# Will this change to a Trainium2 kernel pass its check?

The kernel runs 3 model parts in a row (pe, gru, lumina) on the 8 cores of one Trainium2 chip. It is written with Tile and Bass and kept as a source tree under src/, which a build step joins into one file. The check builds it, runs it in the instruction-level simulator with the race detector on, and compares the outputs with a reference. The source before the change passes.

## The change

~~~diff
--- a/src/common/lanes.py
+++ b/src/common/lanes.py
@@ -1,12 +1,13 @@
 from contextlib import contextmanager
-ENGINES = ("tensor", "vector", "scalar", "gpsimd")
+ENGINES = ("tensor", "vector", "scalar", "gpsimd", "sync")
 class Lanes:
     def __init__(self, kit, name):
         self.kit, self.name = kit, name
-        self.sems = {e: kit.tc.alloc_semaphore(f"{name}_{e}") for e in ENGINES}
+        self.sems = {e: kit.tc.alloc_semaphore(f"{name}_{e}") for e in ENGINES[:4]}
         self.count = dict.fromkeys(ENGINES, 0)
         self.seen = {(a, b): 0 for a in ENGINES for b in ENGINES}
         self.last, self.unmarked = {}, {e: set() for e in ENGINES}
+        self.extra = []
     @contextmanager
     def section(self):
         done = {}
@@ -15,6 +16,8 @@
             for tensor, marks in self.last.items():
                 for engine, n in marks.items():
                     done.setdefault((self.sems[engine], n), []).append(self.kit.arena.placed[tensor][:])
+            for key, tile in self.extra:
+                done.setdefault(key, []).append(tile[:])
             assert not any(self.unmarked.values()), f"unmarked at the end: {self.unmarked}"
     def _waits(self, engine, after):
         need = {}
@@ -52,6 +55,10 @@
     def pool(self, method, *args, after=(), mark=True, **kwargs):
         after = [*after, ("gpsimd", self.count["gpsimd"])]
         return self._emit("gpsimd", method, after, mark, (), args, kwargs)
+    def sp(self, method, *args, after=(), **kwargs):
+        for other, n in self._waits("sync", after):
+            self.kit.nc.sync.wait_ge(self.sems[other], n)
+        return getattr(self.kit.nc.sync, method)(*args, **kwargs)
     def group(self, out, pairs, after=(), **kwargs):
         pairs = list(pairs)
         for i, (lhsT, rhs) in enumerate(pairs):
--- a/src/common/stream.py
+++ b/src/common/stream.py
@@ -16,6 +16,15 @@
         with self.kit.tc.tile_critical(name=f"load{self.n}", done={(sem, 16): [tile[:]] for sem in sems}):
             for sem, (out, src) in zip(sems, pieces):
                 queue.dma_start(out=out, in_=src).then_inc(sem, 16)
+    def load_in(self, L, items, after):
+        n = 0
+        for tile, parts in items:
+            for part in parts:
+                for out, src in _pieces(*part):
+                    sem = self.ring[n]
+                    n += 1
+                    L.sp("dma_start", out=out, in_=src, after=after).then_inc(sem, 16)
+                    L.extra.append(((sem, 16), tile))
 def _pieces(out, src):
     if len(out.shape) < 3:
         return [(out, src)]
--- a/src/lumina/front.py
+++ b/src/lumina/front.py
@@ -3,7 +3,7 @@
 from src.common.warm import warm
 from src.gru import outputs as gru_outputs
 from src.gru.config import SEQ
-from src.lumina import attention, heads
+from src.lumina import attention, heads, load, modulate
 from src.lumina.config import DH, HEADS, KD, KX, OWN, SPLIT, T, TT
 class Front:
     def __init__(self, kit):
@@ -26,10 +26,13 @@
     kit.exchange.gather(lu.nall[:], kit.gru.n[:].rearrange("p k t -> p (k t)"), "R p c -> S p R c", hold=True)
 def run(kit):
     f = Front(kit)
+    gains, late = modulate.gains(f.L), load.late_weights(kit)
     with f.L.section():
         tail = gru_outputs.other_steps(f.L, kit, [f.psum[:, 3], f.psum[:, 4]])
         warm(f.L, f.psum[:, 5], kit.lumina.wqkv[:, 0, 0:512], 6)
+        gains()
         heads.shape_input(f)
+        kit.stream.load_in(f.L, late, [f.ready[0]])
         heads.project(f)
         heads.rotate_and_root(f)
         heads.norm_and_turn(f)
--- a/src/lumina/modulate.py
+++ b/src/lumina/modulate.py
@@ -1,33 +1,44 @@
-from src.common.matmul import accumulate
 from src.common.names import ACTF, ALU, BF, F32, P
 from src.lumina.config import KD, MOD_TILES, MODS
-def silu_of_condition(kit):
-    nc, lu, arena = kit.nc, kit.lumina, kit.arena
-    lu.cols.turn(nc, arena.bank("lu_modbank", [P, 1024], BF), kit.const.ident)
-    cond = lu.cols.cols_of("cond")
-    work = arena.tile("lu_silu", [P, 3, KD], F32)
-    a, b, s = (work[:, i, :] for i in range(3))
-    nc.vector.tensor_scalar_min(a, cond, 0.0)
-    nc.vector.tensor_scalar_max(b, cond, 0.0)
-    nc.scalar.activation(out=a, in_=a, func=ACTF.Exp)
-    nc.scalar.activation(out=b, in_=b, func=ACTF.Exp, scale=-1.0)
-    nc.vector.tensor_tensor(out=b, in0=a, in1=b, op=ALU.add)
-    nc.vector.reciprocal(b, b)
-    nc.vector.tensor_tensor(out=s, in0=a, in1=b, op=ALU.mult)
-    lu.silu = arena.tile("lu_silub", [P, KD], BF)
-    nc.vector.tensor_tensor(out=lu.silu[:], in0=s, in1=cond, op=ALU.mult)
-def modulate(kit):
-    nc, lu, arena = kit.nc, kit.lumina, kit.arena
-    bank = arena.bank("lu_modbank", [P, MOD_TILES], F32)
-    for m in range(MOD_TILES):
-        accumulate(kit, bank[:, m : m + 1], ((lu.wmod[:, k, P * m : P * m + P], lu.silu[:, k : k + 1]) for k in range(KD)))
-    own = arena.tile("lu_modown", [P, MOD_TILES], F32)
-    nc.vector.tensor_tensor(out=own[:], in0=bank[:], in1=lu.cols.cols_of("b_mod"), op=ALU.add)
-    lu.mods = arena.tile("lu_mods", [P, 8, MOD_TILES], F32)
-    kit.exchange.gather(lu.mods[:], own[:], "R p m -> S p R m")
-    lu.more = arena.tile("lu_more", [P, 2, KD], F32)
-    for i, m in enumerate((1, 4)):
-        nc.vector.tensor_scalar_add(lu.more[:, i, :], mod(kit, m), 1.0)
+class Modulation:
+    def __init__(self, kit, L):
+        arena = kit.arena
+        self.kit, self.L, self.m = kit, L, 0
+        self.work = arena.tile("lu_silu", [P, 3, KD], F32)
+        self.silu = arena.tile("lu_silub", [P, KD], BF)
+        self.own = arena.tile("lu_modown", [P, MOD_TILES], F32)
+    def silu_of_condition(self, bank, after):
+        L, cols = self.L, self.kit.lumina.cols
+        turned = L.turn(bank[:, : cols.n], cols.rows[:], after=after, mark=True)
+        read = L.dve("tensor_copy", out=cols.cols[:], in_=bank[:, : cols.n], after=[turned])
+        cond = cols.cols_of("cond")
+        a, b, s = (self.work[:, i, :] for i in range(3))
+        low = L.dve("tensor_scalar_min", a, cond, 0.0, after=[read])
+        high = L.dve("tensor_scalar_max", b, cond, 0.0)
+        low = L.act("activation", out=a, in_=a, func=ACTF.Exp, after=[low])
+        high = L.act("activation", out=b, in_=b, func=ACTF.Exp, scale=-1.0, after=[high])
+        mark = L.dve("tensor_tensor", out=b, in0=a, in1=b, op=ALU.add, after=[low, high])
+        mark = L.dve("reciprocal", b, b, after=[mark])
+        mark = L.dve("tensor_tensor", out=s, in0=a, in1=b, op=ALU.mult, after=[mark])
+        self.ready = L.dve("tensor_tensor", out=self.silu[:], in0=s, in1=cond, op=ALU.mult, after=[mark])
+        return read
+    def piece(self, bank, n, after):
+        w = self.kit.lumina.wmod
+        for m in range(self.m, self.m + n):
+            pairs = [(w[:, k, P * m : P * m + P], self.silu[:, k : k + 1]) for k in range(KD)]
+            self.mark = self.L.group(bank[:, m : m + 1], pairs, after=[self.ready, *after])
+        self.m += n
+    def finish(self, bank):
+        assert self.m == MOD_TILES
+        return self.L.dve("tensor_tensor", out=self.own[:], in0=bank, in1=self.kit.lumina.cols.cols_of("b_mod"), op=ALU.add, after=[self.mark])
+    def gather(self):
+        lu = self.kit.lumina
+        lu.mods = self.kit.arena.tile("lu_mods", [P, 8, MOD_TILES], F32)
+        self.kit.exchange.gather(lu.mods[:], self.own[:], "R p m -> S p R m")
+def gains(L):
+    lu = L.kit.lumina
+    lu.more = L.kit.arena.tile("lu_more", [P, 2, KD], F32)
+    return lambda: [L.dve("tensor_scalar_add", lu.more[:, i, :], mod(L.kit, m), 1.0) for i, m in enumerate((1, 4))]
 def mod(kit, m):
     assert 0 <= m < MODS
     return kit.lumina.mods[:].rearrange("p r i -> p (r i)")[:, KD * m : KD * m + KD]
--- a/src/lumina/plan.py
+++ b/src/lumina/plan.py
@@ -2,7 +2,7 @@
 from src.common.lay import lay, lay_banks
 from src.lumina.config import D, DH, FF, HEADS, KD, KF, KX, MOD_TILES, OWN, QKV, T
 BUFS = [
-    *lay(54 * KB, ("lu_wmod", KD * MOD_TILES * 128 * 2, "setup", "lu_mod")),
+    *lay(54 * KB, ("lu_wmod", KD * MOD_TILES * 128 * 2, "setup", "pe_attn")),
     *lay(
         86 * KB,
         ("lu_wqkv", KD * QKV * 2, "gru_drive", "lu_qkv"),
@@ -19,7 +19,7 @@
         ("lu_yT", KD * OWN * 2, "lu_out", "lu_out"),
         ("lu_mix", 8 * 2 * OWN * 2, "lu_qkv", "lu_swap"),
     ),
-    *lay(22 * KB, ("lu_wgu", KD * 2 * FF * 2, "gru_steps", "lu_ffn")),
+    *lay(22 * KB, ("lu_wgu", KD * 2 * FF * 2, "lu_enter", "lu_ffn")),
     *lay(
         196 * KB,
         ("lu_nall", 8 * KX * OWN * 2, "gru_drive", "lu_qkv"),
@@ -63,7 +63,6 @@
     *lay(189 * KB + 512, ("lu_sums", KD * OWN * 4, "lu_out", "lu_out")),
 ]
 BANKS = [
-    *lay_banks(2, ("lu_modbank", 1, "lu_mod", "lu_mod")),
     *lay_banks(0, ("lu_front", 8, "lu_qkv", "lu_attn")),
     *lay_banks(0, ("lu_back", 4, "lu_oproj", "lu_spread")),
     *lay_banks(0, ("lu_mlp", 5, "lu_ffn", "lu_ffn"), ("lu_mlp2", 3, "lu_ffn", "lu_ffn")),
--- a/src/memory.py
+++ b/src/memory.py
@@ -3,7 +3,7 @@
 from src.lumina import plan as lumina_plan
 from src.pe import plan as pe_plan
 STAGES = (
-    "setup pe_norm pe_qkv pe_attn lu_mod pe_swap pe_oproj pe_up pe_down pe_out gru_drive gru_steps gru_out "
+    "setup pe_norm pe_qkv pe_attn pe_swap pe_oproj pe_up pe_down pe_out gru_drive gru_steps gru_out "
     "lu_enter lu_qkv lu_attn lu_swap lu_oproj lu_spread lu_ffn lu_reduce lu_out"
 ).split()
 CONSTANTS = lay(
@@ -22,13 +22,13 @@
     ("pe_low", 2 * 8, "pe_norm", "pe_attn"),
     ("pe_inv", 2 * 16, "pe_norm", "pe_attn"),
     ("pe_bias", 3 * 4, "pe_norm", "pe_attn"),
-    ("lu_rows", 256, "setup", "lu_mod"),
-    ("lu_cols", 21 * 4, "setup", "lu_mod"),
-    ("lu_silu", 3 * 12 * 4, "setup", "lu_mod"),
-    ("lu_silub", 12 * 2, "setup", "lu_mod"),
-    ("lu_modown", 9 * 4, "lu_mod", "pe_swap"),
+    ("lu_rows", 256, "setup", "pe_attn"),
+    ("lu_cols", 21 * 4, "setup", "pe_attn"),
+    ("lu_silu", 3 * 12 * 4, "setup", "pe_attn"),
+    ("lu_silub", 12 * 2, "setup", "pe_attn"),
+    ("lu_modown", 9 * 4, "setup", "pe_swap"),
     ("lu_mods", 72 * 4, "setup", "lu_out"),
-    ("lu_more", 24 * 4, "lu_mod", "lu_out"),
+    ("lu_more", 24 * 4, "lu_enter", "lu_out"),
     ("lu_root", 2 * 24, "lu_qkv", "lu_qkv"),
     ("lu_trig", 2 * 2 * 32 * 2, "setup", "gru_steps"),
     ("lu_gains", 2 * 64 * 2, "setup", "gru_steps"),
--- a/src/pe/ffn.py
+++ b/src/pe/ffn.py
@@ -1,18 +1,31 @@
 from src.common.names import ACTF, ALU, P
 from src.pe.config import FF, KD, KF
+FIRST = 6
 def up(b):
     L, pe = b.L, b.kit.pe
     b.gelu = []
     part = FF // 4
     scaled = L.dve("tensor_tensor", out=pe.bias_down[:], in0=pe.cols.cols_of("b_down"), in1=pe.cols.cols_of("ls_m"), op=ALU.mult)
-    for m in range(KF):
+    slots = [b.banks.take() for _ in range(FIRST)]
+    for k in range(KD):
+        for m, (slot, bank, free) in enumerate(slots):
+            w, at = pe.wup[P * m // part], P * m % part
+            flags = dict(start=k == 0, stop=k == KD - 1, after=[b.h2_ready[k], *free], mark=k == KD - 1)
+            mark = L.pe("matmul", bank, lhsT=w[:, k, at : at + P], rhs=b.h2[:, k, :], **flags)
+            if k == KD - 1:
+                _gelu(b, m, slot, bank, mark)
+    for m in range(FIRST, KF):
         w, at = pe.wup[P * m // part], P * m % part
         slot, bank, free = b.banks.take()
-        mark = L.group(bank, ((w[:, k, at : at + P], b.h2[:, k, :]) for k in range(KD)), after=[*b.h2_ready, *free])
-        b.gelu.append(L.act("activation", out=b.hid[:, m], in_=bank, func=ACTF.Gelu_apprx_tanh, bias=pe.cols.col("b_up", m), after=[mark]))
-        b.banks.give(slot, b.gelu[-1])
-        if m < KD:
-            b.shifted = L.dve("tensor_scalar", out=pe.x1[:, m], in0=pe.x1[:, m], scalar1=pe.bias_down[:, m : m + 1], scalar2=None, op0=ALU.add, after=[scaled])
+        mark = L.group(bank, ((w[:, k, at : at + P], b.h2[:, k, :]) for k in range(KD)), after=free)
+        _gelu(b, m, slot, bank, mark)
+        if m - FIRST < KD:
+            x1 = pe.x1[:, m - FIRST]
+            b.shifted = L.dve("tensor_scalar", out=x1, in0=x1, scalar1=pe.bias_down[:, m - FIRST : m - FIRST + 1], scalar2=None, op0=ALU.add, after=[scaled])
+def _gelu(b, m, slot, bank, mark):
+    bias = b.kit.pe.cols.col("b_up", m)
+    b.gelu.append(b.L.act("activation", out=b.hid[:, m], in_=bank, func=ACTF.Gelu_apprx_tanh, bias=bias, after=[mark]))
+    b.banks.give(slot, b.gelu[-1])
 def down(b):
     L, pe = b.L, b.kit.pe
     part = KF // 8
--- a/src/pe/finish.py
+++ b/src/pe/finish.py
@@ -17,14 +17,13 @@
         self.free = [self.L.dve("tensor_copy", out=out, in_=self.bank[:HALF, :512], after=[mark])]
 def send(kit):
     pe = kit.pe
-    out = kit.outs[0][:, :].rearrange("(t s j) f -> s t j f", s=8, j=SPAN)
-    for t in range(TILES):
-        half, at = divmod(t * SPAN, HALF)
-        kit.nc.sync.dma_start(out=out[0, t], in_=pe.ytok[at : at + SPAN, half])
     pe.sent = ToRank0(kit, "pe", [2, HALF, D], "a p f -> p a f")
     pe.sent.send(pe.ytok[:])
 def store(kit):
     out = kit.outs[0][:, :].rearrange("(t s j) f -> s t j f", s=8, j=SPAN)
+    for t in range(TILES):
+        half, at = divmod(t * SPAN, HALF)
+        kit.nc.gpsimd.dma_start(out=out[0, t], in_=kit.pe.ytok[at : at + SPAN, half])
     def write(queue, parts):
         rows = parts.rearrange("s a (t j) f -> s (a t) j f", j=SPAN)
         for t in range(TILES):
--- a/src/pe/front.py
+++ b/src/pe/front.py
@@ -1,10 +1,12 @@
 from src.common.lanes import Lanes, Ring
 from src.common.names import BF, F32, P
+from src.lumina.modulate import Modulation
 from src.pe import attention, norm, qkv
 from src.pe.config import CHUNKS, D, HEADS, KD, SPAN, T, TILES
 UNITS = attention.UNITS
 EARLY = 1
 AHEAD = ((4, 3, 3, 3, 3), (3, 3, 3, 2, 2), (3, 3, 3, 2, 2), (2, 2, 1, 1, 1), (1, 1, 1, 1, 1), (0,) * 5)
+MOD_UNITS = (1, 2, 3)
 class Front:
     def __init__(self, kit):
         arena, pe = kit.arena, kit.pe
@@ -29,6 +31,8 @@
         self.smax = Ring([self.psum[:, 6], self.psum[:, 7]])
         self.free = {bank: [] for bank in range(8)}
         self.stats, self.evac = {}, {}
+        self.mod = Modulation(kit, self.L)
+        self.modbank = self.psum[:, 4, 300:309]
         self.projected, self.ready = {}, {}
         self.reduced, self.joined, self.row, self.exp, self.mixed, self.divided = {}, {}, {}, {}, {}, {}
     def bf16(self, bank):
@@ -45,11 +49,13 @@
         qkv.fold_norm(f)
         qkv.fill_rows(f)
         qkv.trig_tables(f)
+        f.free[4] = [f.mod.silu_of_condition(f.bf16(4), f.free[4])]
         todo = _maxima(f)
         _project(f, 0, turn=(2, 3, 4, 5), stats=(4, 5))
         _project(f, 1, turn=(6, 7, 8, 9), stats=(6, 7, 8, 9))
         _project(f, 2, todo=todo)
         _attend(f, todo)
+    return f.mod
 def _project(f, c, turn=(), todo=None, stats=()):
     turn = list(turn)
     for t in stats[::2]:
@@ -103,10 +109,14 @@
                 next(todo)
             if pair == 1 and u > 1 and u % HEADS:
                 attention.store(f, u - 2)
+            if u in MOD_UNITS and pair == 0:
+                f.mod.piece(f.modbank, 3, f.free[4])
             if u and pair >= 1:
                 attention.mix(f, u - 1, pair - 1)
         if u:
             attention.divide(f, u - 1)
+        if u == MOD_UNITS[-1]:
+            f.free[4] = [f.mod.finish(f.modbank)]
     for i in range(attention.unit(last)[4]):
         attention.mix(f, last, i)
     attention.divide(f, last)
--- a/src/pe/outproj.py
+++ b/src/pe/outproj.py
@@ -26,17 +26,11 @@
 def second_norm(b):
     L, pe = b.L, b.kit.pe
     centered, root = b.norm.center(2)
+    rstd = b.norm.rstd(1)
     b.h2_ready = []
-    half = KD // 2
-    gained = [L.dve("tensor_scalar_mul", b.c[:, k], b.c[:, k], pe.cols.col("g_m", k), after=[*centered, b.norm.squared]) for k in range(KD)]
-    for i in range(2):
-        here = slice(half * i, half * i + half)
-        mark = L.dve("tensor_tensor", out=b.c[:, here], in0=b.c[:, here], in1=b.norm.rstd(half), op=ALU.mult, after=[root, *gained])
-        for k in range(half * i, half * i + half):
-            bias = pe.cols.col("b_m", k)
-            if k % 4:
-                done = L.act("activation", out=b.h2[:, k], in_=b.c[:, k], func=ACTF.Identity, bias=bias, after=[mark])
-            else:
-                done = L.dve("tensor_scalar_add", b.h2[:, k], b.c[:, k], bias, after=[mark])
-            b.h2_ready.append(done)
+    for k in range(KD):
+        gain, bias = pe.cols.col("g_m", k), pe.cols.col("b_m", k)
+        c = b.c[:, k]
+        mark = L.dve("scalar_tensor_tensor", out=c, in0=c, scalar=gain, in1=rstd[:, 0], op0=ALU.mult, op1=ALU.mult, after=[root, *centered, b.norm.squared])
+        b.h2_ready.append(L.act("activation", out=b.h2[:, k], in_=c, func=ACTF.Identity, bias=bias, after=[mark]))
 
--- a/src/schedule.py
+++ b/src/schedule.py
@@ -7,7 +7,6 @@
 from src.lumina import front as lu_front
 from src.lumina import load as lu_load
 from src.lumina import mlp as lu_mlp
-from src.lumina import modulate as lu_modulate
 from src.lumina import rope as lu_rope
 from src.pe import back as pe_back
 from src.pe import finish as pe_finish
@@ -29,15 +28,15 @@
     lu_load.small_loads(kit)
     kit.stream.load(lu_load.mod_weights(kit))
     kit.stream.load(pe_load.early_weights(kit))
-    pe_front.run(kit)
+    mod = pe_front.run(kit)
     kit.stream.load(pe_load.own_rows(kit, pid))
     kit.stream.load(pe_load.late_weights(kit))
     pe_outproj.swap(kit)
     pe_norm.own_residual(kit)
     gru_load.small_loads(kit)
     gru_drive.first_state(kit)
-    lu_modulate.silu_of_condition(kit)
-    lu_modulate.modulate(kit)
+    mod.gather()
+    kit.tc.no_sync_barrier()
     lu_load.trig_loads(kit)
     lu_rope.tables(kit)
     kit.stream.load(pe_load.up_weights(kit, "pe_wup2", 2))
@@ -47,7 +46,6 @@
     kit.stream.load(lu_load.early_weights(kit), depth=4)
     gru_run.run(kit)
     pe_finish.send(kit)
-    kit.stream.load(lu_load.late_weights(kit), depth=4)
 def lumina_layer(kit):
     lu_front.gather(kit)
     kit.tc.no_sync_barrier()
~~~

## Review

The change moves modulation into the attention section, puts the late weight loads, issued on sync, inside a lanes section, and rewrites the up projection. What do the lanes sections do for waits, marks and ends?

~~~text
$ cat -n src/common/lanes.py | sed -n '1,80p'
1	from contextlib import contextmanager
2	ENGINES = ("tensor", "vector", "scalar", "gpsimd")
3	class Lanes:
4	    def __init__(self, kit, name):
5	        self.kit, self.name = kit, name
6	        self.sems = {e: kit.tc.alloc_semaphore(f"{name}_{e}") for e in ENGINES}
7	        self.count = dict.fromkeys(ENGINES, 0)
8	        self.seen = {(a, b): 0 for a in ENGINES for b in ENGINES}
9	        self.last, self.unmarked = {}, {e: set() for e in ENGINES}
10	    @contextmanager
11	    def section(self):
12	        done = {}
13	        with self.kit.tc.tile_critical(name=self.name, done=done):
14	            yield self
15	            for tensor, marks in self.last.items():
16	                for engine, n in marks.items():
17	                    done.setdefault((self.sems[engine], n), []).append(self.kit.arena.placed[tensor][:])
18	            assert not any(self.unmarked.values()), f"unmarked at the end: {self.unmarked}"
19	    def _waits(self, engine, after):
20	        need = {}
21	        for other, n in after:
22	            if n > self.seen[engine, other]:
23	                need[other] = max(n, need.get(other, 0))
24	        for other, n in need.items():
25	            self.seen[engine, other] = n
26	        return list(need.items())
27	    def _emit(self, engine, method, after, mark, operands, args, kwargs):
28	        waits = self._waits(engine, after)
29	        issuer = getattr(self.kit.nc, engine)
30	        attach = 0 if engine == "tensor" else 1
31	        for other, n in waits[attach:]:
32	            issuer.wait_ge(self.sems[other], n)
33	        ins = getattr(issuer, method)(*args, **kwargs)
34	        for other, n in waits[:attach]:
35	            ins.wait_op(self.sems[other], n, "sem-ge")
36	        names = self.unmarked[engine]
37	        names.update(ap.tensor.name for ap in (*args, *kwargs.values(), *operands) if hasattr(ap, "tensor"))
38	        if not mark:
39	            return None
40	        ins.then_inc(self.sems[engine], 1)
41	        self.count[engine] += 1
42	        for name in names:
43	            self.last.setdefault(name, {})[engine] = self.count[engine]
44	        names.clear()
45	        return (engine, self.count[engine])
46	    def pe(self, method, *args, after=(), mark=False, **kwargs):
47	        return self._emit("tensor", method, after, mark, (), args, kwargs)
48	    def dve(self, method, *args, after=(), mark=True, **kwargs):
49	        return self._emit("vector", method, after, mark, (), args, kwargs)
50	    def act(self, method, *args, after=(), mark=True, **kwargs):
51	        return self._emit("scalar", method, after, mark, (), args, kwargs)
52	    def pool(self, method, *args, after=(), mark=True, **kwargs):
53	        after = [*after, ("gpsimd", self.count["gpsimd"])]
54	        return self._emit("gpsimd", method, after, mark, (), args, kwargs)
55	    def group(self, out, pairs, after=(), **kwargs):
56	        pairs = list(pairs)
57	        for i, (lhsT, rhs) in enumerate(pairs):
58	            last = i == len(pairs) - 1
59	            mark = self.pe("matmul", out, lhsT=lhsT, rhs=rhs, start=i == 0, stop=last, after=after if i == 0 else (), mark=last, **kwargs)
60	        return mark
61	    def turn(self, out, in_, after=(), mark=False):
62	        rows, base = in_.shape[0], in_.base_partition()
63	        ident = self.kit.const.ident[base : base + rows, base : base + rows]
64	        return self.pe("transpose", out=out, in_=in_, identity=ident, after=after, mark=mark)
65	class Ring:
66	    def __init__(self, bufs, free=None):
67	        self.bufs = bufs
68	        self.free = free or [[] for _ in bufs]
69	        self.at = -1
70	    def take(self):
71	        self.at = (self.at + 1) % len(self.bufs)
72	        return self.at, self.bufs[self.at], self.free[self.at]
73	    def give(self, at, *marks):
74	        self.free[at] = list(marks)
~~~

The lines of src/pe/front.py that the change touches are unread. Which banks does the attention use?

~~~text
$ cat -n src/pe/front.py | sed -n '1,80p'
1	from src.common.lanes import Lanes, Ring
2	from src.common.names import BF, F32, P
3	from src.pe import attention, norm, qkv
4	from src.pe.config import CHUNKS, D, HEADS, KD, SPAN, T, TILES
5	UNITS = attention.UNITS
6	EARLY = 1
7	AHEAD = ((4, 3, 3, 3, 3), (3, 3, 3, 2, 2), (3, 3, 3, 2, 2), (2, 2, 1, 1, 1), (1, 1, 1, 1, 1), (0,) * 5)
8	class Front:
9	    def __init__(self, kit):
10	        arena, pe = kit.arena, kit.pe
11	        self.kit, self.L = kit, Lanes(kit, "front")
12	        self.psum = arena.bank("pe_front", [P, 8, 512], F32)
13	        self.work = arena.tile("pe_stats", [P, TILES, 16], F32)
14	        nrm = arena.tile("pe_nrm", [P, 4, D], BF)
15	        self.nrm = Ring([nrm[:, i] for i in range(4)])
16	        self.hT = arena.tile("pe_hT", [P, KD, T], BF)
17	        self.raw = arena.tile("pe_raw", [P, 2, T], BF)
18	        turned = arena.tile("pe_turned", [P, 2, 2, 512], BF)
19	        self.turned = Ring([turned[:, i] for i in range(2)])
20	        self.bias = arena.tile("pe_bias", [P, 3], F32)
21	        self.cos, self.sin = arena.tile("pe_cos", [P, T], BF), arena.tile("pe_sin", [P, T], BF)
22	        self.pT = arena.tile("pe_pT", [P, 2, TILES, 512], BF)
23	        self.mixn = arena.tile("pe_mixn", [P, 2, 4, P], BF)
24	        self.small = arena.tile("pe_small", [P, 2, 4, 4], F32)
25	        self.low = arena.tile("pe_low", [P, 2, 4], BF)
26	        self.inverse = arena.tile("pe_inv", [P, 2, 4], F32)
27	        pe.mixT = arena.tile("pe_mixT", [P, 8, TILES, SPAN], BF)
28	        self.turn = Ring([self.bf16(0), self.bf16(1)])
29	        self.smax = Ring([self.psum[:, 6], self.psum[:, 7]])
30	        self.free = {bank: [] for bank in range(8)}
31	        self.stats, self.evac = {}, {}
32	        self.projected, self.ready = {}, {}
33	        self.reduced, self.joined, self.row, self.exp, self.mixed, self.divided = {}, {}, {}, {}, {}, {}
34	    def bf16(self, bank):
35	        return self.psum[:, bank].bitcast(BF)
36	def run(kit):
37	    f = Front(kit)
38	    qkv.head_tiles(f)
39	    with f.L.section():
40	        f.L.act("preload_act_table_set", "natural_log_exp_and_others", mark=False)
41	        norm.rows(f, (0, 1))
42	        norm.turn(f, 0)
43	        norm.turn(f, 1)
44	        norm.rows(f, (2, 3))
45	        qkv.fold_norm(f)
46	        qkv.fill_rows(f)
47	        qkv.trig_tables(f)
48	        todo = _maxima(f)
49	        _project(f, 0, turn=(2, 3, 4, 5), stats=(4, 5))
50	        _project(f, 1, turn=(6, 7, 8, 9), stats=(6, 7, 8, 9))
51	        _project(f, 2, todo=todo)
52	        _attend(f, todo)
53	def _project(f, c, turn=(), todo=None, stats=()):
54	    turn = list(turn)
55	    for t in stats[::2]:
56	        norm.rows(f, (t, t + 1))
57	    def between(n=2):
58	        if turn:
59	            norm.turn(f, turn.pop(0))
60	        for _ in range(n if todo else 0):
61	            next(todo)
62	    at, n = CHUNKS[c]
63	    for i in range(2):
64	        qkv.project(f, i, c)
65	        if (i, c) == (0, 0):
66	            qkv.join_bias(f)
67	        qkv.store_raw(f, i, c)
68	        between()
69	    for i in range(2):
70	        qkv.rotate(f, i, c)
71	        for t in range(n // P // 2):
72	            qkv.values(f, c, n // P // 2 * i + t)
73	            between(1 if n == 512 else 2)
74	    qkv.store_values(f, c)
75	    while turn:
76	        norm.turn(f, turn.pop(0))
77	def _maxima(f):
78	    for u in range(EARLY):
79	        for j in range(2):
80	            for i in range(4):
~~~

The change puts load_in after heads.shape_input with f.ready[0] and gains before it. What does src/lumina/front.py do before and after that point, and which tiles does it place?

~~~text
$ cat -n src/lumina/front.py | sed -n '1,60p'
1	from src.common.lanes import Lanes
2	from src.common.names import BF, F32, P
3	from src.common.warm import warm
4	from src.gru import outputs as gru_outputs
5	from src.gru.config import SEQ
6	from src.lumina import attention, heads
7	from src.lumina.config import DH, HEADS, KD, KX, OWN, SPLIT, T, TT
8	class Front:
9	    def __init__(self, kit):
10	        arena, lu = kit.arena, kit.lumina
11	        self.kit, self.L = kit, Lanes(kit, "lumina")
12	        self.psum = arena.bank("lu_front", [P, 8, 512], F32)
13	        self.hT = arena.tile("lu_hT", [P, KD, T], BF)
14	        shape = [P, TT, 2, HEADS, DH]
15	        self.square, self.unit, self.crossed = (arena.tile(f"lu_{n}", shape, F32) for n in ("square", "unit", "crossed2"))
16	        self.qk = arena.tile("lu_qk", shape, BF)
17	        self.root = arena.tile("lu_root", [P, TT, 2, HEADS], F32)
18	        self.v = arena.tile("lu_v", [P, TT, HEADS * DH], BF)
19	        self.qkT = arena.tile("lu_qkT", [DH, 2, HEADS, T], BF)
20	        self.p, self.pT = (arena.tile(f"lu_{n}", [P, HEADS, TT, T], BF) for n in ("p", "pT"))
21	        self.small = arena.tile("lu_small", [P, HEADS, 2, TT], F32)
22	        lu.mix = arena.tile("lu_mix", [SPLIT, 8, 2, OWN], BF)
23	def gather(kit):
24	    lu = kit.lumina
25	    lu.nall = kit.arena.tile("lu_nall", [P, 8, KX * OWN], BF)
26	    kit.exchange.gather(lu.nall[:], kit.gru.n[:].rearrange("p k t -> p (k t)"), "R p c -> S p R c", hold=True)
27	def run(kit):
28	    f = Front(kit)
29	    with f.L.section():
30	        tail = gru_outputs.other_steps(f.L, kit, [f.psum[:, 3], f.psum[:, 4]])
31	        warm(f.L, f.psum[:, 5], kit.lumina.wqkv[:, 0, 0:512], 6)
32	        heads.shape_input(f)
33	        heads.project(f)
34	        heads.rotate_and_root(f)
35	        heads.norm_and_turn(f)
36	        attention.attend(f, tail)
37	        assert SEQ * 2 == OWN
~~~

What f.ready[0] marks has not been shown. Which instruction in src/lumina/heads.py sets ready, what does it follow, and which matmuls read lu_hT?

~~~text
$ cat -n src/lumina/heads.py | sed -n '1,80p'
1	from src.common.names import ACTF, ALU, BF, P
2	from src.common.norms import inverse_root
3	from src.gru.config import SEQ
4	from src.lumina.config import DH, EPS, HEADS, KD, KX, T, TT
5	from src.lumina.modulate import mod
6	QK = 2 * HEADS * DH
7	def shape_input(f):
8	    L, lu = f.L, f.kit.lumina
9	    nall = lu.nall[:].rearrange("p r (k i j) -> p k r i j", k=KX, j=SEQ)
10	    gain, shift = lu.more[:, 0, :], mod(f.kit, 0)
11	    f.ready = []
12	    for i in range(KD):
13	        out = f.hT[:, i].rearrange("p (i r j) -> p r i j", r=8, j=SEQ)
14	        g, s = gain[:, i : i + 1], shift[:, i : i + 1]
15	        if i % 3 == 2:
16	            done = L.act("activation", out=out, in_=nall[:, i % KX], func=ACTF.Identity, bias=s, scale=g)
17	        else:
18	            done = L.dve("tensor_scalar", out=out, in0=nall[:, i % KX], scalar1=g, scalar2=s, op0=ALU.mult, op1=ALU.add)
19	        f.ready.append(done)
20	def project(f):
21	    L, w = f.L, f.kit.lumina.wqkv
22	    f.projected = {}
23	    for k in range(KD):
24	        for t in range(TT):
25	            here = f.hT[:, k, P * t : P * t + P]
26	            flags = dict(start=k == 0, stop=k == KD - 1, after=[f.ready[k]], mark=k == KD - 1)
27	            f.projected[t, "qk"] = L.pe("matmul", f.psum[:, t, :QK], lhsT=here, rhs=w[:, k, :QK], **flags)
28	            f.projected[t, "v"] = L.pe("matmul", f.psum[:, (2, 7)[t], : QK // 2], lhsT=here, rhs=w[:, k, QK:], **flags)
29	def _views(f, t):
30	    return f.psum[:, t, :QK].rearrange("p (q h e) -> p q h e", q=2, h=HEADS), f.square[:, t], f.unit[:, t], f.root[:, t], f.crossed[:, t]
31	def squares(f, t, after):
32	    L = f.L
33	    qk, square, _, root, _ = _views(f, t)
34	    for q in range(2):
35	        for h in range(HEADS):
36	            mark = L.act("activation", out=square[:, q, h], in_=qk[:, q, h], func=ACTF.Square, accum_out=root[:, q, h : h + 1], after=[f.projected[t, "qk"], *after])
37	    f.rooted[t] = inverse_root(L, root, root, EPS, 1.0 / DH, [mark])
38	    f.values = L.act("copy", out=f.v[:, t], in_=f.psum[:, (2, 7)[t], : QK // 2], after=[f.projected[t, "v"]])
39	    return mark
40	def rotate(f, t, after):
41	    L, lu = f.L, f.kit.lumina
42	    qk, _, unit, _, crossed = _views(f, t)
43	    ready = [f.projected[t, "qk"], *after]
44	    table = lu.straight[:, t].rearrange("p q i two -> p q (i two)")[:, :, None, :].to_broadcast([P, 2, HEADS, DH])
45	    straight = L.dve("tensor_tensor", out=unit, in0=qk, in1=table, op=ALU.mult, after=ready)
46	    pairs = qk.rearrange("p q h (i two) -> p q h i two", two=2)
47	    out = crossed.rearrange("p q h (i two) -> p q h i two", two=2)
48	    for two in range(2):
49	        table = lu.crossed[:, t, :, None, :, two].to_broadcast([P, 2, HEADS, DH // 2])
50	        mark = L.dve("tensor_tensor", out=out[:, :, :, :, two], in0=pairs[:, :, :, :, 1 - two], in1=table, op=ALU.mult, after=ready)
51	    f.rotated[t] = L.dve("tensor_tensor", out=unit, in0=unit, in1=crossed, op=ALU.add, after=[straight, mark])
52	    return mark
53	def rotate_and_root(f):
54	    f.rotated, f.rooted = {}, {}
55	    first = squares(f, 0, [])
56	    second = rotate(f, 1, [])
57	    rotate(f, 0, [first])
58	    squares(f, 1, [second])
59	def norm_and_turn(f):
60	    L = f.L
61	    shape = [P, 2, HEADS, DH]
62	    for t in range(TT):
63	        _, _, unit, root, _ = _views(f, t)
64	        after = [f.rotated[t], f.rooted[t]]
65	        done = L.dve("tensor_tensor", out=f.qk[:, t], in0=unit, in1=root[:, :, :, None].to_broadcast(shape), op=ALU.mult, after=after)
66	        bank = f.psum[:DH, 5 + t].bitcast(BF)[:, : 2 * HEADS * P].rearrange("e (q h t) -> e q h t", q=2, h=HEADS)
67	        for q in range(2):
68	            for h in range(HEADS):
69	                mark = L.turn(bank[:, q, h, :], f.qk[:, t, q, h, :], after=[done], mark=(q, h) == (1, HEADS - 1))
70	        f.turned = L.act("copy", out=f.qkT[:, :, :, P * t : P * t + P], in_=bank, after=[mark])
71	    assert T == TT * P
~~~

That gains() writes lu_more and that shape_input reads it on two engines is seen so far. Line 13 of src/common/lanes.py opens the section as a tile_critical with a done map. Which pages in docs/ explain what done requires?

~~~text
$ grep -rnE 'done=|done map|tile_critical' docs
(library or docs, not printed)
~~~

The grep pointed to docs/trainium-docs/programming-models/02-tile.md lines 118 to 160, where counts under done start at the entry of a section. What exactly must a shared semaphore satisfy?

~~~text
$ cat -n docs/trainium-docs/programming-models/02-tile.md | sed -n '114,168p'
(library or docs, not printed)
~~~

Those lines say that values under done count from entry and that the body has to add exactly the largest value on every path. Which further duties of the kernel does the numbered list after line 168 give?

~~~text
$ cat -n docs/trainium-docs/programming-models/02-tile.md | sed -n '168,200p'
(library or docs, not printed)
~~~

Those lines confirm that a body must order its own instructions. In src/lumina/front.py the change runs gains() on the vector engine without passing a mark to line 16 of src/lumina/heads.py. What does other_steps emit before that point, and does it leave a scalar wait on vector?

~~~text
$ cat -n src/gru/outputs.py | sed -n '1,80p'
1	from src.common.names import ALU, BF, ENG, F32, P
2	from src.common.norms import ColumnNorm
3	from src.common.rank0 import ToRank0
4	from src.gru.config import D, KD, LAST, ROWS, SEQ, STEPS
5	from src.gru.drive import tokens
6	from src.lumina.config import EPS
7	FIRST = ROWS - LAST
8	def _project(L, gru, bank, rows, after):
9	    n = rows.stop - rows.start
10	    out = bank[:, : KD * n].rearrange("p (m t) -> p m t", t=n)
11	    for m in range(KD):
12	        pairs = [(gru.wo[:, k, P * m : P * m + P], gru.trail[:, k].rearrange("p i j -> p (i j)")[:, rows]) for k in range(KD)]
13	        mark = L.group(out[:, m], pairs, after=after)
14	    return out, mark
15	def last_steps(g):
16	    L, gru = g.L, g.kit.gru
17	    at, bank, free = g.products.take()
18	    out, mark = _project(L, gru, bank, slice(FIRST, ROWS), [g.ready, *free])
19	    g.done = L.dve("tensor_tensor", out=gru.yT[:, :, FIRST:], in0=out, in1=g.shifted[:], op=ALU.add, after=[mark, g.based])
20	def norm(g):
21	    L, arena, gru = g.L, g.kit.arena, g.kit.gru
22	    L.act("preload_act_table_set", "natural_log_exp_and_others", mark=False)
23	    shape = [P, KD, LAST]
24	    c, sq, gru.n = arena.tile("lu_c0", shape, F32), arena.tile("lu_sq0", shape, BF), arena.tile("lu_n0", shape, BF)
25	    stat = arena.tile("lu_stat0", [P, 2, LAST], F32)
26	    x = gru.yT[:, :, FIRST:]
27	    column = ColumnNorm(L, x, x, c[:], sq[:], g.psum[:, 7, : 2 * LAST].rearrange("p (i t) -> p i t", i=2), stat[:], EPS)
28	    for i in range(KD):
29	        column.add(i, [g.done])
30	    centered, root = column.center(1)
31	    L.dve("tensor_tensor", out=gru.n[:], in0=c[:], in1=column.rstd(KD), op=ALU.mult, after=[*centered, root])
32	def other_steps(L, kit, banks):
33	    gru = kit.gru
34	    gru.ytok = kit.arena.tile("gru_ytok", [ROWS, D], BF)
35	    out, mark = _project(L, gru, banks[0], slice(0, FIRST), [])
36	    for k in range(KD):
37	        x = tokens(kit, k)[:, :FIRST]
38	        mark = L.dve("scalar_tensor_tensor", out=gru.yT[:, k, :FIRST], in0=out[:, k], scalar=gru.cols.col("b_o", k), in1=x, op0=ALU.add, op1=ALU.add, after=[mark])
39	    rows = banks[1].bitcast(BF)
40	    for k in range(KD):
41	        turned = L.turn(rows[:ROWS, P * k : P * k + P], gru.yT[:, k, :], after=[mark], mark=k == KD - 1)
42	    return L.act("copy", out=gru.ytok[:], in_=rows[:ROWS, :D], after=[turned])
43	def send_and_store(kit):
44	    gru = kit.gru
45	    out = kit.outs[1][:, :].rearrange("(t s j) f -> s t j f", s=8, j=SEQ)
46	    for t in range(STEPS):
47	        kit.nc.sync.dma_start(out=out[0, t], in_=gru.ytok[SEQ * t : SEQ * t + SEQ, :])
48	    def write(queue, parts):
49	        for t in range(STEPS):
50	            queue.dma_start(out=out[1:8, t].rearrange("s j f -> j s f"), in_=parts[:, SEQ * t : SEQ * t + SEQ].rearrange("s j f -> j s f"))
51	    to = ToRank0(kit, "gru", [ROWS, D], "p f -> p f")
52	    to.send(gru.ytok[:])
53	    to.store(ENG.Pool, write)
~~~

src/gru/outputs.py lines 38 to 42 make the scalar copy wait on tensor, whose marks precede gains; no line read makes scalar wait on the gains marks before line 16 of src/lumina/heads.py. The rest of src/pe/front.py around _attend was not shown. In which order do the units issue maxima, mixing and division there?

~~~text
$ cat -n src/pe/front.py | sed -n '77,115p'
77	def _maxima(f):
78	    for u in range(EARLY):
79	        for j in range(2):
80	            for i in range(4):
81	                yield attention.scores_max(f, u, i, j)
82	    late = None
83	    for u, (c, _) in enumerate(UNITS):
84	        for n, (i, j) in enumerate((i, j) for i in range(CHUNKS[c][1] // P) for j in range(2 if u < EARLY else 0, 3)):
85	            if n == 3 and late is not None:
86	                yield attention.place_max(f, late)
87	                late = None
88	            yield attention.scores_max(f, u, i, j)
89	        attention.join_max(f, u)
90	        late = u
91	    yield attention.place_max(f, late)
92	    while True:
93	        yield None
94	def _attend(f, todo):
95	    f.scores = Ring([f.psum[:, 0:2], f.psum[:, 2:4]], [f.turn.free[0] + f.turn.free[1], f.free[2] + f.free[3]])
96	    last = len(UNITS) - 1
97	    for u in range(last + 1):
98	        while u not in f.row:
99	            next(todo)
100	        for pair in range(TILES // 2):
101	            attention.scores(f, u, pair)
102	            for _ in range(AHEAD[u][pair]):
103	                next(todo)
104	            if pair == 1 and u > 1 and u % HEADS:
105	                attention.store(f, u - 2)
106	            if u and pair >= 1:
107	                attention.mix(f, u - 1, pair - 1)
108	        if u:
109	            attention.divide(f, u - 1)
110	    for i in range(attention.unit(last)[4]):
111	        attention.mix(f, last, i)
112	    attention.divide(f, last)
113	    attention.store(f, last)
~~~

The uses of bank 4 decide whether the modulation sums at columns 300 to 308 conflict. Which engines read and write that bank in mix, divide and store of src/pe/attention.py?

~~~text
$ cat -n src/pe/attention.py | sed -n '1,80p'
1	from src.common.names import ACTF, ALU, AX, P
2	from src.pe.config import CHUNKS, HEADS, SCALE, SPAN, TILES
3	UNITS = [(c, h) for c in (1, 2, 0) for h in range(HEADS)]
4	def unit(u):
5	    c, h = UNITS[u]
6	    at, n = CHUNKS[c]
7	    return c, h, at, n, n // P
8	def scores_max(f, u, i, j):
9	    L, pe = f.L, f.kit.pe
10	    c, h, at, n, tiles = unit(u)
11	    key, width = CHUNKS[j]
12	    slot, bank, free = f.smax.take()
13	    q = pe.q[h][:, at + P * i : at + P * i + P]
14	    mark = L.pe("matmul", bank[:, :width], lhsT=q, rhs=pe.k[h][:, key : key + width], start=True, stop=True, after=[f.ready[0, c], f.ready[1, j], f.filled, *free], mark=True)
15	    f.reduced[u] = L.dve("tensor_reduce", out=f.small[:, u % 2, i, j : j + 1], in_=bank[:, :width], axis=AX.X, op=ALU.max, after=[mark])
16	    f.smax.give(slot, f.reduced[u])
17	def join_max(f, u):
18	    tiles = unit(u)[4]
19	    out, parts = f.low[:, u % 2, :tiles], f.small[:, u % 2, :tiles, 0:3]
20	    f.joined[u] = f.L.dve("tensor_reduce", out=out, in_=parts, axis=AX.X, op=ALU.max, negate=True, after=[f.reduced[u]])
21	def place_max(f, u):
22	    L = f.L
23	    c, h, at, n, tiles = unit(u)
24	    row = f.bf16(5)
25	    for i in range(tiles):
26	        turned = L.turn(row[64:65, P * i : P * i + P], f.low[:, u % 2, i : i + 1], after=[f.joined[u], *f.free[5]], mark=i == tiles - 1)
27	    f.row[u] = L.act("copy", out=f.kit.pe.q[h][64:65, at : at + n], in_=row[64:65, :n], after=[turned])
28	    f.free[5] = [f.row[u]]
29	def scores(f, u, pair):
30	    L, pe = f.L, f.kit.pe
31	    c, h, at, n, tiles = unit(u)
32	    slot, bank, free = f.scores.take()
33	    for i in range(2):
34	        key = P * (2 * pair + i)
35	        mark = L.pe("matmul", bank[:, i, :n], lhsT=pe.k[h][:, key : key + P], rhs=pe.q[h][:, at : at + n], start=True, stop=True, after=[f.row[u], *free], mark=i == 1)
36	    out = f.pT[:, u % 2, 2 * pair : 2 * pair + 2, :n]
37	    f.exp[u] = L.act("activation", out=out, in_=bank[:, :, :n], func=ACTF.Exp, scale=SCALE, after=[mark, *f.mixed.get(u - 2, [])])
38	    f.scores.give(slot, f.exp[u])
39	def mix(f, u, i):
40	    c, h, at, n, tiles = unit(u)
41	    done = f.mixed.setdefault(u, [])
42	    if i >= tiles or len(done) > i:
43	        return
44	    pairs = [(f.pT[:, u % 2, t, P * i : P * i + P], f.kit.pe.v65[:, t, h, :]) for t in range(TILES)]
45	    done.append(f.L.group(f.psum[:, 4, 65 * i : 65 * i + 65], pairs, after=[f.exp[u], f.ready[2, 2], *f.free[4]]))
46	def divide(f, u):
47	    L = f.L
48	    c, h, at, n, tiles = unit(u)
49	    bank = f.psum[:, 4, : 65 * tiles].rearrange("p (t e) -> p t e", e=65)
50	    inverse = f.inverse[:, u % 2, :tiles]
51	    mark = L.dve("reciprocal", inverse, bank[:, :, 64], after=f.mixed[u])
52	    shape = [P, tiles, 64]
53	    out = f.mixn[:, c % 2, :tiles, 64 * h : 64 * h + 64]
54	    f.divided[u] = L.dve("tensor_tensor", out=out, in0=bank[:, :, 0:64], in1=inverse[:, :, None].to_broadcast(shape), op=ALU.mult, after=[mark])
55	    f.free[4] = [f.divided[u]]
56	def store(f, u):
57	    L = f.L
58	    c, h, at, n, tiles = unit(u)
59	    first = at // P
60	    bank = f.bf16(5)
61	    for i in range(tiles):
62	        mark = L.turn(bank[:, P * i : P * i + P], f.mixn[:, c % 2, i, :], after=[f.divided[u - 1], f.divided[u], *f.free[5]], mark=i == tiles - 1)
63	    src = bank[:, :n].rearrange("p (t s j) -> p s t j", s=8, j=SPAN)
64	    out = f.kit.pe.mixT[:, :, first : first + tiles, :]
65	    f.free[5] = [L.act("activation", out=out, in_=src, func=ACTF.Identity, bias=f.bias[:, 2:3], after=[mark])]
~~~

Bank 4 carries mix columns below 260, and divide sets free[4]; src/pe/qkv.py is unread. Which engines use bank 4 there, and do all of them leave marks in f.free[4]?

~~~text
$ cat -n src/pe/qkv.py | sed -n '12,91p'
12	    for tile in pe.k:
13	        L.pool("memset", tile[64:65, :], 1.0)
14	    f.filled = L.pool("memset", pe.v65[:, :, :, 64:65], 1.0)
15	def fold_norm(f):
16	    L, pe = f.L, f.kit.pe
17	    bank = f.psum[:, 5]
18	    f.weights = []
19	    for i, w in enumerate(pe.wqkv):
20	        mark = L.group(bank[:, i : i + 1], [(w[:, k, :], pe.first[:, 1, k : k + 1]) for k in range(KD)])
21	        gain = pe.first[:, 0, :, None].to_broadcast([P, KD, P])
22	        op = L.pool if i else L.dve
23	        f.weights.append(op("tensor_tensor", out=w[:], in0=w[:], in1=gain, op=ALU.mult, after=[mark]))
24	    f.free[5] = [mark]
25	def join_bias(f):
26	    L, cols = f.L, f.kit.pe.cols
27	    bank = f.bf16(4)
28	    turned = L.turn(bank[:, : cols.n], cols.rows[:], mark=True)
29	    mark = L.dve("tensor_copy", out=cols.cols[:], in_=bank[:, : cols.n], after=[turned])
30	    for i, name in enumerate(("b_q", "b_k", "b_v")):
31	        done = L.dve("tensor_tensor", out=f.bias[:, i : i + 1], in0=f.psum[:, 5, i : i + 1], in1=cols.col(name), op=ALU.add, after=[mark, *f.free[5]])
32	    f.free[4], f.free[5] = [mark], [done]
33	    f.biased = done
34	def wide_trig(kit):
35	    pe = kit.pe
36	    pe.wide = kit.arena.tile("pe_trig128", [P, 2, TILES, HEADS, 32, 2], BF)
37	    for i in range(2):
38	        for h in range(HEADS):
39	            for two in range(2):
40	                kit.nc.gpsimd.tensor_copy(out=pe.wide[:, i, :, h, :, two], in_=pe.trig[:, i])
41	def trig_tables(f):
42	    L, wide = f.L, f.kit.pe.wide
43	    for i, table in enumerate((f.cos, f.sin)):
44	        banks = f.psum[:, (6, 2)[i] : (6, 2)[i] + 2].rearrange("p b n -> p (b n)").bitcast(BF)
45	        for t in range(TILES):
46	            mark = L.turn(banks[:, P * t : P * t + P], wide[:, i, t].rearrange("p h i two -> p (h i two)"), mark=t == TILES - 1)
47	        src = banks[:, :T].rearrange("f (t p) -> f p t", p=P)
48	        f.trig = L.act("copy", out=table[:].rearrange("f (p t) -> f p t", t=TILES), in_=src, after=[mark])
49	        for bank in range(2):
50	            f.free[(6, 2)[i] + bank] = [f.trig]
51	    f.smax.free = [f.free[6], f.free[7]]
52	def project(f, i, c):
53	    at, n = CHUNKS[c]
54	    bank = f.psum[:, 2 + i]
55	    tiles = [f.evac[t] for t in range(at // P, (at + n) // P)]
56	    pairs = [(f.kit.pe.wqkv[i][:, k, :], f.hT[:, k, at : at + n]) for k in range(KD)]
57	    f.projected[i] = f.L.group(bank[:, :n], pairs, after=[*tiles, f.weights[i], *f.free[2 + i]])
58	def store_raw(f, i, c):
59	    at, n = CHUNKS[c]
60	    out, bias = f.raw[:, i, at : at + n], f.bias[:, i : i + 1]
61	    done = f.L.act("activation", out=out, in_=f.psum[:, 2 + i, :n], func=ACTF.Identity, bias=bias, after=[f.projected[i], f.biased])
62	    f.free[2 + i] = [done]
63	def rotate(f, i, c):
64	    L, pe = f.L, f.kit.pe
65	    at, n = CHUNKS[c]
66	    cols = slice(at, at + n)
67	    (raw,) = f.free[2 + i]
68	    slot, work, free = f.turned.take()
69	    straight, crossed = work[:, 0], work[:, 1]
70	    bank = f.psum[:, 4]
71	    mark = L.pe("matmul", bank[:, :n], lhsT=f.kit.const.turn[:], rhs=f.raw[:, i, cols], start=True, stop=True, after=[raw, *f.free[4]], mark=True)
72	    a = L.pool("tensor_tensor", out=straight[:, :n], in0=f.raw[:, i, cols], in1=f.cos[:, cols], op=ALU.mult, after=[raw, f.trig, *free])
73	    b = L.dve("tensor_tensor", out=crossed[:, :n], in0=bank[:, :n], in1=f.sin[:, cols], op=ALU.mult, after=[mark, f.trig, *free])
74	    f.free[4] = [b]
75	    for h, out in enumerate((pe.q, pe.k)[i]):
76	        rows = slice(64 * h, 64 * h + 64)
77	        done = L.dve("tensor_tensor", out=out[0:64, cols], in0=straight[rows, :n], in1=crossed[rows, :n], op=ALU.add, after=[a, b])
78	    f.turned.give(slot, done)
79	    f.ready[i, c] = done
80	def values(f, c, i):
81	    L = f.L
82	    t = CHUNKS[c][0] // P + i
83	    pairs = [(f.hT[:, k, P * t : P * t + P], f.kit.pe.wqkv[2][:, k, :]) for k in range(KD)]
84	    f.values = L.group(f.psum[:, 5, P * i : P * i + P], pairs, after=[f.evac[t], f.weights[2], *f.free[5]])
85	def store_values(f, c):
86	    at, n = CHUNKS[c]
87	    tiles = n // P
88	    src = f.psum[:, 5, :n].rearrange("p (t h e) -> p t h e", t=tiles, h=HEADS)
89	    done = f.L.act("copy", out=f.kit.pe.v65[:, at // P : at // P + tiles, :, 0:64], in_=src, after=[f.values])
90	    f.free[5] = [done]
91	    f.ready[2, c] = done
~~~

In src/pe/qkv.py line 28 passes no after although the new code uses bank 4 first. Does the check report unordered accesses?

## Verdict

1. The change moves the lu_more gains and the condition transpose into lanes sections, where Tile adds no waits between instructions.
2. lu_more: the old vector writes were ordinary code, which Tile ordered before the section. Now gains() writes it on vector, marks unused. src/lumina/heads.py line 16 reads gain on scalar without after. The last scalar wait before it (src/gru/outputs.py line 42) is on a tensor mark that rests on vector marks before gains. Nothing orders write and read, so the race detector likely fires.
3. Bank 4: silu_of_condition transposes into it and vector copies it out, leaving free[4]. src/pe/qkv.py line 28 transposes into bank 4 without after, and line 32 drops the mark. The project waits ahead of it (line 57) likely name only earlier marks: a second likely race.
4. Modulation sums: columns 300 to 308 lie beyond 65*4 = 260; pieces wait for free[4], divide waits for mixed, finish for its own mark. So these sums likely do not conflict.
5. Two accesses to lu_more that nothing orders weigh most: a data race.

Forecast: data race.

## The check

~~~text
tile_stack_pe_gru_lumina.py: 45 modules, 1797 lines
E   concourse.bass_interp.WorkerRaceCondition: Worker process crashed during simulation: 1 (exit code 1), 2 (exit code 1), 3 (exit code 1), 4 (exit code 1), 5 (exit code 1), 6 (exit code 1), 7 (exit code 1), 8 (exit code 1)
E   Worker 1 raised bass_rust.PsumBankConflict: PSUM bank conflict (core 0): PE WRITE(pe_front_0_271) and the earlier DVE READ(pe_front_0_271) both use PSUM bank 4, partitions 0-31, and nothing orders them: the earlier instruction is DVE instruction #23 and engine PE is only synchronized with DVE instructions through #22. Two engines may not access one 2048-byte PSUM bank within the same 32-partition quadrant at the same time, reads included and whether or not their bytes overlap (here partitions 0-127 on DVE and 0-127 on PE): the bank is one single-ported RAM per partition and the hardware does not arbitrate. On trn2 the NEFF runs to completion and NRT reports TRAINIUM_NC_ERROR_TYPE_PSUM_COLLISION (NRT_EXEC_COMPLETED_WITH_ERR, code 1004), a colliding read can return corrupted data and a colliding Activation or DVE write is mostly dropped; measured for every pairing of a PE write, an Activation read or write and a DVE read or write in one block, clean across quadrants and across banks. Order the two with a semaphore wait, or put them on different banks. (neuron-cc's scheduler fences 
E   Prior Instruction I-395 : DVE TensorCopy wait:S[front_tensor]>=8 out=[dt.float32@lu_cols_208_set:[[21, 128], [1, 21]]] in=[dt.bfloat16@pe_front_0_271_set+4096:[[8192, 128], [1, 21]]]  update:S[front_vector]++1 layer=timed_kernel
E   Current Instruction I-424 :  PE Matmult wait:S[DMASW0_88]>=32 out=[dt.bfloat16@pe_front_0_271_set+4096:[[8192, 128], [1, 83]]] in=[dt.bfloat16@ident_100_set:[[128, 83], [1, 83]], dt.bfloat16@pe_rows_121_set:[[128, 83], [1, 128]]] start_tensor_calc=True stop_tensor_calc=True is_transpose=True tile_size=(128, 128) tile_position=(0, 0)  update:S[front_tensor]++1 layer=timed_kernel
E   Prior READ AP: PhysicalAccessPattern(ap=[[8192, 128], [1, 21]], offset=4096, dtype=dt.bfloat16, dynamic_ap_info=None, memref='pe_front_0_271', memsetref='pe_front_0_271_set', shape_register=None, bass_ap=None)
E   Current WRITE AP: PhysicalAccessPattern(ap=[[8192, 128], [1, 83]], offset=4096, dtype=dt.bfloat16, dynamic_ap_info=None, memref='pe_front_0_271', memsetref='pe_front_0_271_set', shape_register=None, bass_ap=None)
E   Prior Instruction Traceback:
E     File "test_sim_stack_pe_gru_lumina.py", line 1161, in test_tile_stack_pe_gru_lumina
E       _rtest()
E     File "test_sim_stack_pe_gru_lumina.py", line 867, in test_tile_stack_pe_gru_lumina
E       _ret = tile_stack_pe_gru_lumina_kernel(tc, ins, outs)
E     File "src/main.py:20, in tile_stack_pe_gru_lumina_kernel
E       schedule__run(kit)
E     File "src/schedule.py:19, in schedule__run
E       schedule__pe_layer(kit)
E     File "src/schedule.py:31, in schedule__pe_layer
E       mod = pe_front__run(kit)
E     File "src/pe/front.py:52, in pe_front__run
E       f.free[4] = [f.mod.silu_of_condition(f.bf16(4), f.free[4])]
E     File "src/lumina/modulate.py:13, in silu_of_condition
E       read = L.dve("tensor_copy", out=cols.cols[:], in_=bank[:, : cols.n], after=[turned])
E     File "src/common/lanes.py:52, in dve
E       return self._emit("vector", method, after, mark, (), args, kwargs)
E     File "src/common/lanes.py:36, in _emit
E       ins = getattr(issuer, method)(*args, **kwargs)
E   Current Instruction Traceback:
E     File "test_sim_stack_pe_gru_lumina.py", line 1161, in test_tile_stack_pe_gru_lumina
E       _rtest()
E     File "test_sim_stack_pe_gru_lumina.py", line 867, in test_tile_stack_pe_gru_lumina
E       _ret = tile_stack_pe_gru_lumina_kernel(tc, ins, outs)
E     File "src/main.py:20, in tile_stack_pe_gru_lumina_kernel
E       schedule__run(kit)
E     File "src/schedule.py:19, in schedule__run
E       schedule__pe_layer(kit)
E     File "src/schedule.py:31, in schedule__pe_layer
E       mod = pe_front__run(kit)
E     File "src/pe/front.py:54, in pe_front__run
E       pe_front___project(f, 0, turn=(2, 3, 4, 5), stats=(4, 5))
E     File "src/pe/front.py:72, in pe_front___project
E       pe_qkv__join_bias(f)
...
E       return self._emit("tensor", method, after, mark, (), args, kwargs)
E     File "src/common/lanes.py:36, in _emit
E       ins = getattr(issuer, method)(*args, **kwargs)
E   (The other workers' errors are in this exception's `raised`, and on stderr.)
1 failed
~~~

## Finding the cause

The check reported a PSUM bank conflict on bank 4, between the vector copy of silu_of_condition and the transpose of join_bias; the lu_more pair is not in the output. Does the kernel pass once join_bias waits for f.free[4], or does another unordered pair then show?

The message names a PE write to pe_front, bank 4, against the earlier DVE read, instruction #23, while PE is synchronized with DVE only through #22. The read is the tensor_copy in silu_of_condition (src/lumina/modulate.py line 13), called from src/pe/front.py line 52, and its mark goes to f.free[4]. The write is the transpose in join_bias (src/pe/qkv.py line 28 before the patch), which passes no after and so never uses f.free[4]. Before the change bank 4 had no earlier user in the section, so the missing wait did no harm. The added call of silu_of_condition in src/pe/front.py, ahead of _project(f, 0), set the bank 4 conflict off.

~~~diff
--- a/src/pe/qkv.py
+++ b/src/pe/qkv.py
@@ -25,7 +25,7 @@
 def join_bias(f):
     L, cols = f.L, f.kit.pe.cols
     bank = f.bf16(4)
-    turned = L.turn(bank[:, : cols.n], cols.rows[:], mark=True)
+    turned = L.turn(bank[:, : cols.n], cols.rows[:], after=f.free[4], mark=True)
     mark = L.dve("tensor_copy", out=cols.cols[:], in_=bank[:, : cols.n], after=[turned])
     for i, name in enumerate(("b_q", "b_k", "b_v")):
         done = L.dve("tensor_tensor", out=f.bias[:, i : i + 1], in0=f.psum[:, 5, i : i + 1], in1=cols.col(name), op=ALU.add, after=[mark, *f.free[5]])
~~~

The bank 4 conflict should disappear, since PE waits for the vector mark of the copy. The check likely still fails later with a race on lu_more, written on vector by gains() and read on scalar at line 16 of src/lumina/heads.py without a wait.

~~~text
tile_stack_pe_gru_lumina.py: 45 modules, 1797 lines
E   concourse.bass_interp.WorkerRaceCondition: Worker process crashed during simulation: 1 (exit code 1), 2 (exit code 1), 4 (exit code 1), 5 (exit code 1), 6 (exit code 1), 7 (exit code 1), 8 (exit code 1)
E   Worker 1 raised bass_rust.RaceCondition: Single-core race (core 0)
E   READ(lu_more_4791) without proper synchronization with prior op WRITE(lu_more_4791) which is DVE instruction #267, but this READ is only synchronized with DVE instructions through #265.
E   Prior Instruction I-4852 : DVE TensorScalarPtr wait:S[DMAHOSTGEN3_88]>=16 out=[dt.float32@lu_more_4791_set:[[24, 128], [1, 12]]] in=[dt.float32@lu_mods_1571_set+12:[[72, 128], [1, 12]], 1] op0=AluOpType.add reverse0=False op1=AluOpType.bypass reverse1=False apply_transpose=False is_tensor_scalar_addr=False is_scalar_tensor_tensor=False is_tensor_tensor_scan=False negate_second_output=False  update:S[lumina_vector]++1 layer=timed_kernel
E   Current Instruction I-4854 : DVE TensorScalarPtr wait:S[DMAHOSTGEN3_88]>=32 out=[dt.bfloat16@lu_hT_4779_set:[[3072, 128], [16, 8], [128, 2], [1, 16]]] in=[dt.bfloat16@lu_nall_4121_set:[[1536, 128], [192, 8], [1, 32]], dt.float32@lu_more_4791_set:[[24, 128], [1, 1]], dt.float32@lu_mods_1571_set:[[72, 128], [1, 1]]] op0=AluOpType.mult reverse0=False op1=AluOpType.add reverse1=False apply_transpose=False is_tensor_scalar_addr=False is_scalar_tensor_tensor=False is_tensor_tensor_scan=False negate_second_output=False  update:S[lumina_vector]++1 layer=timed_kernel
E   Prior WRITE AP: PhysicalAccessPattern(ap=[[24, 128], [1, 12]], offset=0, dtype=dt.float32, dynamic_ap_info=None, memref='lu_more_4791', memsetref='lu_more_4791_set', shape_register=None, bass_ap=None)
E   Current READ AP: PhysicalAccessPattern(ap=[[24, 128], [1, 1]], offset=0, dtype=dt.float32, dynamic_ap_info=None, memref='lu_more_4791', memsetref='lu_more_4791_set', shape_register=None, bass_ap=None)
E   Shadow view of prior WRITE:1838
E   Shadow view of current READ:1888
E   Prior Instruction Traceback:
E     File "test_sim_stack_pe_gru_lumina.py", line 1161, in test_tile_stack_pe_gru_lumina
E       _rtest()
E     File "test_sim_stack_pe_gru_lumina.py", line 867, in test_tile_stack_pe_gru_lumina
E       _ret = tile_stack_pe_gru_lumina_kernel(tc, ins, outs)
E     File "src/main.py:20, in tile_stack_pe_gru_lumina_kernel
E       schedule__run(kit)
E     File "src/schedule.py:21, in schedule__run
E       schedule__lumina_layer(kit)
E     File "src/schedule.py:53, in schedule__lumina_layer
E       lumina_front__run(kit)
E     File "src/lumina/front.py:33, in lumina_front__run
E       gains()
E     File "src/lumina/modulate.py:41, in <lambda>
E       return lambda: [L.dve("tensor_scalar_add", lu.more[:, i, :], lumina_modulate__mod(L.kit, m), 1.0) for i, m in enumerate((1, 4))]
E     File "src/common/lanes.py:52, in dve
E       return self._emit("vector", method, after, mark, (), args, kwargs)
E     File "src/common/lanes.py:36, in _emit
E       ins = getattr(issuer, method)(*args, **kwargs)
E   Current Instruction Traceback:
E     File "test_sim_stack_pe_gru_lumina.py", line 1161, in test_tile_stack_pe_gru_lumina
E       _rtest()
E     File "test_sim_stack_pe_gru_lumina.py", line 867, in test_tile_stack_pe_gru_lumina
E       _ret = tile_stack_pe_gru_lumina_kernel(tc, ins, outs)
E     File "src/main.py:20, in tile_stack_pe_gru_lumina_kernel
E       schedule__run(kit)
E     File "src/schedule.py:21, in schedule__run
E       schedule__lumina_layer(kit)
E     File "src/schedule.py:53, in schedule__lumina_layer
E       lumina_front__run(kit)
E     File "src/lumina/front.py:34, in lumina_front__run
...
E     File "src/common/lanes.py:36, in _emit
E       ins = getattr(issuer, method)(*args, **kwargs)
E   caused by RuntimeError: in instruction I-4854: OpDebugInfo(OpDebugInfoData { op_name: None, tensorizer_id: None, filename: Some("tile_stack_pe_gru_lumina.py"), lineno: Some(456), bass_funcname: Some("common_lanes__Lanes._emit"), kernel_name: Some("test_tile_stack_pe_gru_lumina:timed_kernel"), 
E   (The other workers' errors are in this exception's `raised`, and on stderr.)
1 failed
~~~

The last output showed the bank 4 conflict gone and a second unordered pair: the vector write of lu_more in gains() and the vector read in shape_input; line 16 of src/lumina/heads.py reads lu_more on scalar, also without after. Does the kernel pass once both readers wait for the marks that gains() returns?

The message names a READ of lu_more by DVE instruction I-4854 against the WRITE I-4852, DVE instruction #267, with synchronization only through #265. The write is the first tensor_scalar_add of gains() (src/lumina/modulate.py line 41), called at src/lumina/front.py line 33. The read is the scaling of lu_nall into lu_hT in shape_input (src/lumina/heads.py line 18), called at src/lumina/front.py line 34; line 16 reads the same gain on ACT. Between the instructions of a lanes section Tile adds no waits, even within one engine, and shape_input passes no after. Before the change modulate() wrote lu_more outside a section, in code that Tile orders before the section. The bare call gains() in src/lumina/front.py, whose returned marks are dropped, set the race off.

~~~diff
--- a/src/lumina/front.py
+++ b/src/lumina/front.py
@@ -30,8 +30,7 @@
     with f.L.section():
         tail = gru_outputs.other_steps(f.L, kit, [f.psum[:, 3], f.psum[:, 4]])
         warm(f.L, f.psum[:, 5], kit.lumina.wqkv[:, 0, 0:512], 6)
-        gains()
-        heads.shape_input(f)
+        heads.shape_input(f, gains())
         kit.stream.load_in(f.L, late, [f.ready[0]])
         heads.project(f)
         heads.rotate_and_root(f)
--- a/src/lumina/heads.py
+++ b/src/lumina/heads.py
@@ -4,7 +4,7 @@
 from src.lumina.config import DH, EPS, HEADS, KD, KX, T, TT
 from src.lumina.modulate import mod
 QK = 2 * HEADS * DH
-def shape_input(f):
+def shape_input(f, after):
     L, lu = f.L, f.kit.lumina
     nall = lu.nall[:].rearrange("p r (k i j) -> p k r i j", k=KX, j=SEQ)
     gain, shift = lu.more[:, 0, :], mod(f.kit, 0)
@@ -13,9 +13,9 @@
         out = f.hT[:, i].rearrange("p (i r j) -> p r i j", r=8, j=SEQ)
         g, s = gain[:, i : i + 1], shift[:, i : i + 1]
         if i % 3 == 2:
-            done = L.act("activation", out=out, in_=nall[:, i % KX], func=ACTF.Identity, bias=s, scale=g)
+            done = L.act("activation", out=out, in_=nall[:, i % KX], func=ACTF.Identity, bias=s, scale=g, after=after)
         else:
-            done = L.dve("tensor_scalar", out=out, in0=nall[:, i % KX], scalar1=g, scalar2=s, op0=ALU.mult, op1=ALU.add)
+            done = L.dve("tensor_scalar", out=out, in0=nall[:, i % KX], scalar1=g, scalar2=s, op0=ALU.mult, op1=ALU.add, after=after)
         f.ready.append(done)
 def project(f):
     L, w = f.L, f.kit.lumina.wqkv
~~~

The vector and scalar reads of lu_more now wait for both marks of gains(), which are issued earlier on vector, so no cycle of waits arises there. The kernel likely passes; the new loads of load_in on the sync queue are the part still unproven by a run.

~~~text
tile_stack_pe_gru_lumina.py: 45 modules, 1796 lines
Relative error of output 0 in the simulator: 2.964e-03
Relative error of output 1 in the simulator: 3.948e-03
Relative error of output 2 in the simulator: 4.400e-03
1 passed
~~~

The fix was run again with one part left out at a time (lines of the changed kernel):
- src/lumina/front.py:33: needed; without it: E   TypeError: lumina_heads__shape_input() missing 1 required positional argument: 'after'
- src/lumina/heads.py:7: needed; without it: E   TypeError: lumina_heads__shape_input() takes 1 positional argument but 2 were given
- src/lumina/heads.py:16: needed; without it: E   concourse.bass_interp.WorkerRaceCondition: Worker process crashed during simulation: 1 (exit code 1), 2 (exit code 1), 3 (exit code 1), 4 (exit code 1), 5 (exit code 1), 6 (exit code 1), 7 (exit c
- src/lumina/heads.py:18: needed; without it: E   concourse.bass_interp.WorkerRaceCondition: Worker process crashed during simulation: 1 (exit code 1), 2 (exit code 1), 3 (exit code 1), 4 (exit code 1), 5 (exit code 1), 6 (exit code 1), 7 (exit c
- src/pe/qkv.py:28: needed; without it: E   concourse.bass_interp.WorkerRaceCondition: Worker process crashed during simulation: 1 (exit code 1), 2 (exit code 1), 3 (exit code 1), 4 (exit code 1), 5 (exit code 1), 6 (exit code 1), 7 (exit c

## Why

The change left accesses inside two lanes sections unordered. In src/pe/front.py the added silu_of_condition made vector read PSUM bank 4 ahead of the transpose in join_bias, where src/pe/qkv.py line 28 passed no after; the first run reported PsumBankConflict. With that wait added, the second run reported RaceCondition on lu_more, written by gains() and read by shape_input on vector with no wait for that write. Passing the marks of gains() to the vector and scalar readers gave a pass. Leaving out the patch at line 28, or at line 16 or 18 of src/lumina/heads.py, brought a WorkerRaceCondition back.

In these runs, an access added ahead of existing instructions in a lanes section conflicted with a later one that nothing ordered behind it, and the kernel passed once these later ones waited for its mark.

Read before the verdict: src/common/lanes.py:1-80, src/pe/front.py:1-80, src/lumina/front.py:1-60, src/lumina/heads.py:1-80, docs/trainium-docs/programming-models/02-tile.md:114-168, docs/trainium-docs/programming-models/02-tile.md:168-200, src/gru/outputs.py:1-80, src/pe/front.py:77-115, src/pe/attention.py:1-80, src/pe/qkv.py:12-91.
